# Will this change to a Trainium2 kernel pass its check?

The kernel runs 3 model parts in a row (swinl, fnetl, tinyllama) on the 8 cores of one Trainium2 chip. It is written with Tile and Bass and kept as a source tree under src/, which a build step joins into one file. The check builds it, runs it in the instruction-level simulator with the race detector on, and compares the outputs with a reference. The source before the change passes.

## The change

~~~diff
--- a/src/swinl/load.py
+++ b/src/swinl/load.py
@@ -9,10 +9,10 @@
     width = src.shape[1]
     view = bass.AP(src, heads[0] * width + c.POS - 127 - P, [[1, 32], [width, len(heads)], [1, c.BIAS]])
     return [(tile, tile[0:32, :, :], view)]
-def spread_bias(net, i):
+def spread_bias(net, i, on_act):
     bias = net[f"s_bias{i}"]
     for a in range(1, 4):
-        copy = net.nc.scalar.copy if a == 3 else net.nc.vector.tensor_copy
+        copy = net.nc.scalar.copy if a in on_act else net.nc.vector.tensor_copy
         copy(bias[32 * a : 32 * a + 32, :, 0 : 3 * P], bias[0:32, :, 32 * a : 32 * a + 3 * P])
 def load_qkv(net):
     return [load for w in (c.WK, c.WQ, c.WV) for load in w.loads(net)]
--- a/src/swinl/run.py
+++ b/src/swinl/run.py
@@ -9,16 +9,16 @@
 def start(net, stream):
     first, early, late, _ = net.vec.groups
     qkv = s_load.load_qkv(net)
-    stream.issue("first", s_load.load_x(net) + qkv)
-    stream.issue("bias", first.loads(net) + s_load.load_bias(net, 0) + early.loads(net) + s_load.load_bias(net, 1), queue=net.nc.scalar)
+    net.read_core([ENG.PE, ENG.DVE, ENG.Pool])
+    stream.issue("first", s_load.load_x(net) + qkv[:1] + early.loads(net) + qkv[1:])
+    stream.issue("bias", first.loads(net) + s_load.load_bias(net, 0) + s_load.load_bias(net, 1), queue=net.nc.scalar)
     build_zeros(net)
-    net.read_core([ENG.PE, ENG.DVE, ENG.Pool])
     build_first(net)
     preload(net, ACT.Exp)
     s_load.clear_rows(net)
     stream.issue("attention", s_load.load_wo(net) + s_load.load_rows(net) + late.loads(net))
     stream.issue("mlp", s_load.load_mlp(net))
-    warm(net, 9)
+    warm(net, 11)
     s_qkv.norm_in(net, lambda: first.turn(net))
     build_rest(net)
     net.nc.gpsimd.memset(net.tile("t_got")[:], 0.0)
@@ -28,8 +28,8 @@
     s_qkv.turn_in(net)
     for j in range(3):
         s_qkv.project_k(net, j, lambda: j or early.turn(net))
-    for i in range(2):
-        s_load.spread_bias(net, i)
+    s_load.spread_bias(net, 0, ())
+    s_load.spread_bias(net, 1, (2, 3))
     for j in range(2):
         s_qkv.project_q(net, j)
     s_qkv.project_v(net, 0)
~~~

## Review

The diff reorders the loads in start, moves read_core ahead of them and gives spread_bias a new argument. This reading of src/swinl/run.py asks what stands around both hunks: which engines get work before and after the moved lines, and what the stream and net.vec.groups are in the caller.

~~~text
$ cat -n src/swinl/run.py | sed -n '1,75p'
1	from src.common.banks import ALL_BANKS
2	from src.common.base import ACT, ENG
3	from src.common.consts import build_first, build_rest, build_zeros
4	from src.common.filler import warm
5	from src.common.tables import preload
6	from src.fnetl import load as f_load
7	from src.swinl import attend, load as s_load, mlp as s_mlp, proj as s_proj, qkv as s_qkv
8	from src.tinyllama import config as t_config, load as t_load, mlp as t_mlp
9	def start(net, stream):
10	    first, early, late, _ = net.vec.groups
11	    qkv = s_load.load_qkv(net)
12	    stream.issue("first", s_load.load_x(net) + qkv)
13	    stream.issue("bias", first.loads(net) + s_load.load_bias(net, 0) + early.loads(net) + s_load.load_bias(net, 1), queue=net.nc.scalar)
14	    build_zeros(net)
15	    net.read_core([ENG.PE, ENG.DVE, ENG.Pool])
16	    build_first(net)
17	    preload(net, ACT.Exp)
18	    s_load.clear_rows(net)
19	    stream.issue("attention", s_load.load_wo(net) + s_load.load_rows(net) + late.loads(net))
20	    stream.issue("mlp", s_load.load_mlp(net))
21	    warm(net, 9)
22	    s_qkv.norm_in(net, lambda: first.turn(net))
23	    build_rest(net)
24	    net.nc.gpsimd.memset(net.tile("t_got")[:], 0.0)
25	def swin(net, stream):
26	    ex = net.ex
27	    _, early, late, last = net.vec.groups
28	    s_qkv.turn_in(net)
29	    for j in range(3):
30	        s_qkv.project_k(net, j, lambda: j or early.turn(net))
31	    for i in range(2):
32	        s_load.spread_bias(net, i)
33	    for j in range(2):
34	        s_qkv.project_q(net, j)
35	    s_qkv.project_v(net, 0)
36	    net.banks.use(range(2))
37	    attend.soften(net, 0, 0)
38	    s_qkv.project_q(net, 2)
39	    attend.soften(net, 0, 1)
40	    s_qkv.project_v(net, 1)
41	    attend.soften(net, 0, 2)
42	    mixes = f_load.load_mix(net)
43	    stream.issue("cos", f_load.load_rows(net) + last.loads(net) + mixes[:2])
44	    steps = [(t, g) for t in range(2) for g in range(4)]
45	    for i, (t, g) in enumerate(steps):
46	        turned = attend.turn(net, t, g)
47	        if i + 3 < len(steps):
48	            attend.soften(net, *steps[i + 3])
49	        if (t, g) == (1, 2):
50	            stream.issue("sin", mixes[2:] + f_load.load_mlp(net), gate=turned)
51	        warm(net, g < 2)
52	        if g == 3:
53	            attend.mix(net, t)
54	            if t == 0:
55	                s_proj.peer_tokens(net)
56	                ex.swap("att", net["s_att_in"][:], net["s_att"][:])
57	                s_proj.residual_in(net)
58	    net.banks.use(ALL_BANKS)
59	    preload(net, ACT.Gelu_apprx_tanh)
60	    stream.issue("gate", t_load.load_gate(net))
61	    late.turn(net)
62	    s_proj.own_tokens(net)
63	    warm(net, 9)
64	    s_proj.norm_mid(net)
65	    warm(net, 2)
66	    ex.swap("h2", net["s_h2_in"][:], net["s_h2T"][:])
67	    t_mlp.clear(net, t_config.BLOCKS[:1])
68	    stream.issue("down_0", t_load.load_down(net, t_config.BLOCKS[:1]))
69	    s_mlp.up(net, 1)
70	    s_mlp.own(net, 0)
71	    last.turn(net)
72	    net.nc.gpsimd.memset(net.tile("f_pq")[:], 0.0)
73	    s_mlp.up(net, 0)
74	    for n in range(2):
75	        s_mlp.partial(net, n)
~~~

The lines showed that stream.issue at lines 12 and 13 passes the names "first" and "bias", the latter on net.nc.scalar, and that early is turned inside project_k at line 30. From those calls, this grep over src asks where issue, loads, turn, read_core and spread_bias are defined and who else calls spread_bias.

~~~text
$ grep -rnE 'def (issue|loads|turn|read_core|spread_bias|warm|load_x|turn_in|project_k|norm_in|soften|build_zeros|build_first|wait|load_bias)\b|spread_bias|s_bias|class .*(Stream|Vec)' src
src/swinl/config.py:19:    "swinl_pos_bias": ("hbm", None), "swinl_w_o": ("hbm", None),
src/swinl/plan.py:12:        add(f"s_bias{i}", [P, len(heads), c.BIAS], BF, "s_load", "s_attn")
src/swinl/run.py:32:        s_load.spread_bias(net, i)
src/swinl/attend.py:15:        bias = net[f"s_bias{i}"][:, head - c.BIAS_HEADS[i][0], ds(half * P, 2 * P)]
src/swinl/attend.py:20:def soften(net, t, g):
src/swinl/attend.py:29:def turn(net, t, g):
src/swinl/load.py:4:def load_x(net):
src/swinl/load.py:7:def load_bias(net, i):
src/swinl/load.py:8:    tile, src, heads = net.tile(f"s_bias{i}"), net.ins["swinl_pos_bias"], c.BIAS_HEADS[i]
src/swinl/load.py:12:def spread_bias(net, i):
src/swinl/load.py:13:    bias = net[f"s_bias{i}"]
src/swinl/qkv.py:13:def norm_in(net, between):
src/swinl/qkv.py:22:def turn_in(net):
src/swinl/qkv.py:29:def project_k(net, j, between):
src/common/filler.py:5:def warm(net, n):
src/common/stream.py:3:class Stream:
src/common/stream.py:7:    def issue(self, name, loads, gate=None, queue=None):
src/common/consts.py:13:def build_zeros(net):
src/common/consts.py:15:def build_first(net):
src/common/vectors.py:2:class Vectors:
src/common/vectors.py:17:    def loads(self, net):
src/common/vectors.py:26:    def turn(self, net):
src/common/vectors.py:42:class VectorSet:
src/common/weights.py:26:    def loads(self, net):
src/common/exchange.py:19:    def turn(self, name, got, sent):
src/common/exchange.py:21:    def wait(self, name, count, *buffers, block=False):
src/common/net.py:10:    def read_core(self, engines=None):
src/fnetl/load.py:16:def build_first(net, i):
~~~

The grep placed Stream at src/common/stream.py line 3 and spread_bias with its one caller at run.py line 32. Hazards so far: a load's semaphore count or queue order, early rows turned too soon, bias bands copied on the wrong engine, and read_core ahead of the loads. How does stream.py's issue pick queues and signal completion?

~~~text
$ cat -n src/common/stream.py | sed -n '1,40p'
1	from src.common.order import after
2	RING = 16
3	class Stream:
4	    def __init__(self, net):
5	        self.net, self.turn = net, 0
6	        self.ring = [net.tc.alloc_semaphore(f"weights_{i}") for i in range(RING)]
7	    def issue(self, name, loads, gate=None, queue=None):
8	        tc, queue = self.net.tc, queue or self.net.nc.sync
9	        for lo in range(0, len(loads), RING):
10	            done = {}
11	            with tc.tile_critical(name=f"load_{name}_{lo}", done=done):
12	                section = tc.active_crit_inst
13	                for tile, dst, src in loads[lo : lo + RING]:
14	                    sem = self.ring[self.turn % RING]
15	                    self.turn += 1
16	                    queue.dma_start(dst, src).then_inc(sem, 16)
17	                    done[(sem, 16)] = [tile[:]]
18	            if gate is not None:
19	                after(tc, section, gate, f"stream batch {name} is gated")
~~~

The grep in src also placed Vectors at src/common/vectors.py line 2, with loads at line 17 and turn at line 26. The diff moves the loads of early from net.nc.scalar to net.nc.sync, the default in stream.py line 8. Which tiles do loads write, which bank does turn use, and do the groups share one tile or rows?

~~~text
$ cat -n src/common/vectors.py | sed -n '1,60p'
1	from src.common.base import BF, F32, P
2	class Vectors:
3	    def __init__(self, group, row=(), tile=()):
4	        self.group, self.row, self.tile, self.at, n = group, row, tile, {}, 0
5	        for name, length in [*tile, *row]:
6	            assert length % P == 0
7	            self.at[name] = (n, length // P)
8	            n += length // P
9	        self.turned = sum(length // P for _, length in tile)
10	        self.n = n
11	    def plan(self, plan, first, last):
12	        if self.tile:
13	            plan.add(self.group + "_raw", [P, P], BF, first, last)
14	        if self.row:
15	            plan.add(self.group + "_row", [P, self.n - self.turned], BF, first, last)
16	        plan.add(self.group + "_cols", [P, self.n], F32, first, last)
17	    def loads(self, net):
18	        out = []
19	        for name, _ in self.row:
20	            row, (r, k) = net.tile(self.group + "_row"), self.at[name]
21	            out.append((row, row[:, r - self.turned : r - self.turned + k], net.ins[name].rearrange("(p k) -> p k", p=P)))
22	        for name, _ in self.tile:
23	            raw, (r, k) = net.tile(self.group + "_raw"), self.at[name]
24	            out.append((raw, raw[r : r + k, :], net.ins[name].rearrange("(a b) -> a b", b=P)))
25	        return out
26	    def turn(self, net):
27	        nc, cols = net.nc, net.tile(self.group + "_cols")
28	        if self.row:
29	            nc.vector.tensor_copy(cols[:, self.turned :], net[self.group + "_row"][:, : self.n - self.turned])
30	        if self.turned:
31	            bank = net.banks.bf16(P)
32	            nc.tensor.transpose(bank[:, : self.turned], net[self.group + "_raw"][: self.turned, :],
33	                                net["ident"][: self.turned, : self.turned])
34	            nc.vector.tensor_copy(cols[:, : self.turned], bank[:, : self.turned])
35	    def col(self, net, name, j=0):
36	        r, k = self.at[name]
37	        assert j < k
38	        return net[self.group + "_cols"][:, r + j : r + j + 1]
39	    def cols(self, net, name):
40	        r, k = self.at[name]
41	        return net[self.group + "_cols"][:, r : r + k]
42	class VectorSet:
43	    def __init__(self, *groups):
44	        self.groups = groups
45	        self.of = {name: g for g in groups for name in g.at}
46	    def plan(self, plan, first, last):
47	        for g in self.groups:
48	            g.plan(plan, first, last)
49	    def col(self, net, name, j=0):
50	        return self.of[name].col(net, name, j)
51	    def cols(self, net, name):
52	        return self.of[name].cols(net, name)
~~~

The grep in src also showed s_bias read at src/swinl/attend.py line 15 and soften at line 20. For the hazard that a band of s_bias is read before its copy, which engine reads the bias there, over which partitions and columns, and does anything but Tile order it?

~~~text
$ cat -n src/swinl/attend.py | sed -n '1,50p'
1	from src.common.base import ACT, ALU, AX, P, ds
2	from src.common.colnorm import widen
3	from src.common.filler import warm
4	from src.common.turns import transpose_blocks
5	from src.swinl import config as c
6	GROUPS = [[(0, 0), (1, 0), (0, 1), (1, 1)], [(0, 2), (1, 2), (0, 3), (1, 3)], [(2, 0), (2, 1)], [(2, 2), (2, 3)]]
7	PLACE = {4 * chunk + i: (g, s) for g, heads in enumerate(GROUPS) for s, (chunk, i) in enumerate(heads)}
8	def slots(g):
9	    return [(s, 4 * chunk + i, chunk, i) if len(GROUPS[g]) == 4 else (2 * s, 4 * chunk + i, chunk, i)
10	            for s, (chunk, i) in enumerate(GROUPS[g])]
11	def scores(net, t, g, out):
12	    nc, half = net.nc, net.own if t == 0 else net.peer
13	    for s, head, _, _ in slots(g):
14	        i = head // len(c.BIAS_HEADS[0])
15	        bias = net[f"s_bias{i}"][:, head - c.BIAS_HEADS[i][0], ds(half * P, 2 * P)]
16	        nc.tensor.matmul(out[:, s, :], net["flip"][:], bias, start=s % 2 == 0, stop=False, skip_group_check=True)
17	    for s, _, chunk, i in sorted(slots(g), key=lambda x: (x[2], x[3])):
18	        rows = slice(32 * i, 32 * i + 32)
19	        nc.tensor.matmul(out[:, s, :], net["s_qT"][rows, chunk, t], net["s_kT"][rows, chunk], start=False, stop=True, skip_group_check=True)
20	def soften(net, t, g):
21	    nc, nmax, p = net.nc, net.tile(f"s_nmax{t}"), net.tile(f"s_p{g}")
22	    two = net.banks.two(4, 2 * P)
23	    scores(net, t, g, two)
24	    each, (chunk, i) = len(GROUPS[g]) // 2, GROUPS[g][0]
25	    out = nmax[:].rearrange("p (ch i) -> p i ch", i=4)[:, i : i + 2, chunk : chunk + each]
26	    nc.vector.tensor_reduce(out, two[:].rearrange("p (b s) r -> p b s r", b=2)[:, :, :each], AX.X, ALU.max, negate=True)
27	    for j, (s, head, _, _) in enumerate(slots(g)):
28	        nc.scalar.activation(p[:, j].rearrange("p a b -> p (a b)"), two[:, s, :], ACT.Exp, bias=nmax[:, head : head + 1])
29	def turn(net, t, g):
30	    nc, p, pT, n = net.nc, net[f"s_p{g}"], net.tile(f"s_pT{g}"), 2 * len(GROUPS[g])
31	    bank = net.banks.bf16(n, P)
32	    transpose_blocks(nc, bank, [p[:, i // 2, i % 2, :] for i in range(n)], net["ident"])
33	    return (nc.scalar.copy if (t, g) == (0, 1) else nc.vector.tensor_copy)(pT[:].rearrange("p h r t -> p (h r) t"), bank[:])
34	def mix(net, t):
35	    nc, inv, m, out = net.nc, net.tile(f"s_sum{t}"), net.tile(f"s_mix{t}"), net.tile(f"s_mixT{t}")
36	    bank = net.banks.f32(c.HEADS, c.HD + 1)
37	    for head in range(c.HEADS):
38	        g, s = PLACE[head]
39	        for r in range(2):
40	            nc.tensor.matmul(bank[:, head, :], net[f"s_pT{g}"][:, s, r], net["s_v"][:, r, head, :], start=r == 0, stop=r == 1)
41	    warm(net, 3)
42	    nc.vector.reciprocal(inv[:], bank[:, :, c.HD])
43	    nc.vector.tensor_tensor(m[:].rearrange("p (h e) -> p h e", e=c.HD), bank[:, :, 0 : c.HD],
44	                            inv[:].unsqueeze(2).broadcast_to([P, c.HEADS, c.HD]), ALU.mult)
45	    bank = net.banks.bf16(c.KC, P)
46	    transpose_blocks(nc, bank, [m[:, j * P : (j + 1) * P] for j in range(c.KC)], net["ident"])
47	    warm(net, 2)
48	    nc.vector.tensor_tensor(out[:], bank[:], widen(net.vec.cols(net, "swinl_b_v"), P), ALU.add)
~~~

The grep in src placed read_core at src/common/net.py line 10, which the diff moves ahead of both issue calls. For the hazard that an engine or queue blocks or a core register is read early, what does read_core emit, and how does net handle tiles and indexing?

~~~text
$ cat -n src/common/net.py | sed -n '1,60p'
1	from src.common.arena import Arena
2	from src.common.banks import Banks
3	class Net:
4	    def __init__(self, tc, ins, outs, plan):
5	        self.tc, self.nc, self.ins, self.outs = tc, tc.nc, ins, outs
6	        self.arena = Arena(tc, plan)
7	        self.banks = Banks(tc)
8	        self.t = {}
9	        self.first = {}
10	    def read_core(self, engines=None):
11	        self.pid = self.nc.partition_id(engines)
12	        self.own = self.pid % 2
13	        self.peer = 1 - self.own
14	    def __getitem__(self, name):
15	        return self.t[name]
16	    def tile(self, name):
17	        if name not in self.t:
18	            self.t[name] = self.arena.tile(name)
19	        return self.t[name]
20	    def close(self):
21	        self.banks.close()
22	        self.arena.close()
~~~

stream.py lines 9 to 17 cut a batch at RING 16 and take semaphores in turn; vectors.py gives one load per name; scores reads all partitions of s_bias in a PE matmul; partition_id is what read_core calls. Open: ring reuse, early rows, arena slots, warm's bank. From the lists in start, how many loads have x, qkv, first and early?

~~~text
$ grep -rnE 'Vectors?(Set)?\(|^ *(early|first|late|last|vec) *=|load_x|W[KQV]\b|def loads|out\.append|_raw\b|"(swinl|fnetl)_[a-z0-9_]+", [A-Za-z0-9_. *]+\)|BIAS_HEADS =|s_x"|"swinl_x"' src
src/swinl/proj.py:24:        x = net["s_x"][:, ds(net.own, 1), cols].rearrange("p a n -> p (a n)")
src/swinl/config.py:14:BIAS_HEADS = (range(0, 8), range(8, 12))
src/swinl/config.py:16:    "swinl_x": (("core_a", "core_b"), None),
src/swinl/config.py:22:FIRST = dict(row=[("swinl_g_a", D), ("swinl_b_a", D)])
src/swinl/config.py:23:EARLY = dict(tile=[("swinl_b_k", C), ("swinl_b_q", C), ("swinl_b_v", C)])
src/swinl/config.py:24:LATE = dict(row=[("swinl_g_m", D), ("swinl_b_m", D), ("swinl_b_up", H)])
src/swinl/config.py:25:WQ = Weight("s_wq", "swinl_w_q", KD, C, 6, major="row")
src/swinl/config.py:26:WK = Weight("s_wk", "swinl_w_k", KD, C, 6, major="row")
src/swinl/config.py:27:WV = Weight("s_wv", "swinl_w_v", KD, C, 6, major="row")
src/swinl/mlp.py:13:        return lambda bank: nc.scalar.activation(hid[:, n, :], bank[:], ACT.Gelu_apprx_tanh, bias=net.vec.col(net, "swinl_b_up", n))
src/swinl/plan.py:5:    add("s_x", [P, 2, c.D], BF, "s_load", "s_proj")
src/swinl/plan.py:6:    for w in (c.WQ, c.WK, c.WV):
src/swinl/run.py:12:    stream.issue("first", s_load.load_x(net) + qkv)
src/swinl/load.py:4:def load_x(net):
src/swinl/load.py:5:    tile = net.tile("s_x")
src/swinl/load.py:6:    return [(tile, tile[:], net.ins["swinl_x"].rearrange("(t p) n -> p t n", p=P))]
src/swinl/load.py:18:    return [load for w in (c.WK, c.WQ, c.WV) for load in w.loads(net)]
src/swinl/qkv.py:14:    nc, x, hn = net.nc, net["s_x"], net.tile("s_hn")
src/swinl/qkv.py:32:    accumulate(nc, bank[:], [(c.WK.at(net, k, cols), hT[:, k]) for k in range(c.KD)])
src/swinl/qkv.py:34:    nc.scalar.activation(kT[:, j], bank[:], ACT.Identity, bias=net.vec.col(net, "swinl_b_k", j))
src/swinl/qkv.py:38:    accumulate(nc, bank[:], [(c.WQ.at(net, k, cols), hT[:, k]) for k in range(c.KD)])
src/swinl/qkv.py:41:                                net.vec.col(net, "swinl_b_q", j), c.SCALE, ALU.add, ALU.mult)
src/swinl/qkv.py:46:    accumulate(nc, bank[:], [(hT[:, k, t], c.WV.at(net, k)) for k in range(c.KD)])
src/schedule.py:29:    vec = VectorSet(Vectors("vf", **s_config.FIRST), Vectors("va", **s_config.EARLY), Vectors("vb", **s_config.LATE), Vectors("vc", tile=f_config.VECTORS + t_config.VECTORS))
src/common/vectors.py:13:            plan.add(self.group + "_raw", [P, P], BF, first, last)
src/common/vectors.py:17:    def loads(self, net):
src/common/vectors.py:21:            out.append((row, row[:, r - self.turned : r - self.turned + k], net.ins[name].rearrange("(p k) -> p k", p=P)))
src/common/vectors.py:23:            raw, (r, k) = net.tile(self.group + "_raw"), self.at[name]
src/common/vectors.py:24:            out.append((raw, raw[r : r + k, :], net.ins[name].rearrange("(a b) -> a b", b=P)))
src/common/vectors.py:32:            nc.tensor.transpose(bank[:, : self.turned], net[self.group + "_raw"][: self.turned, :],
src/common/weights.py:26:    def loads(self, net):
src/tinyllama/mlp.py:32:    first = [(i, w, net.banks.f32(c.T)) for i in range(2) for w in (c.WG, c.WU)]
src/build.py:194:        out.append(f"# ---- {name}")
src/fnetl/norm.py:45:        out.append((at, rows, p, slot))
src/fnetl/config.py:15:VECTORS = [("fnetl_g_a0", D), ("fnetl_b_a0", D), ("fnetl_b_m0up", H), ("fnetl_b_m0down", D), ("fnetl_g_b0", D), ("fnetl_b_b0", D)]
src/fnetl/mlp.py:12:        out, bias = hid[:, j, :].rearrange("p (r t) -> p r t", r=8), net.vec.col(net, "fnetl_b_m0up", j)
src/fnetl/mlp.py:25:                             bias=net.vec.col(net, "fnetl_b_m0up", j))
src/fnetl/mlp.py:35:                last = i == each - 1 and j == c.KH - 1
src/fnetl/load.py:8:        out.append((tile, tile[:], net.ins[f"fnetl_{name}_t"].rearrange("(i p) s -> p i s", p=P)))
~~~

The grep gave one x load, two first loads (config.py line 22), three early loads (line 23, group "va" in schedule.py line 29), and qkv from three Weights of argument 6; their load counts were not shown. How many loads does weights.py line 26 produce for each, and are its tiles separate?

~~~text
$ cat -n src/common/weights.py | sed -n '1,50p'
1	from src.common.base import BF, P
2	class Weight:
3	    def __init__(self, name, source, tiles, cols, step, major="tile", rest=0, first=0):
4	        self.name, self.source, self.tiles, self.cols, self.step = name, source, tiles, cols, step
5	        self.major, self.rest, self.block = major, rest, slice(first, first + cols)
6	        self.parts = [(k, min(k + step, tiles)) for k in range(0, tiles, step)]
7	    def plan(self, plan, born, dies):
8	        for i, (lo, hi) in enumerate(self.parts):
9	            plan.add(f"{self.name}.{i}", [P, hi - lo, self.cols], BF, born, dies)
10	        if self.rest:
11	            plan.add(f"{self.name}.rest", [P, 1, self.cols], BF, born, dies)
12	    def view(self, net, lo, hi):
13	        full = net.ins[self.source][0 : self.tiles * P, self.block]
14	        return full.rearrange("(k p) n -> p k n" if self.major == "tile" else "(p k) n -> p k n", p=P)[:, lo:hi, :]
15	    def clear(self, net):
16	        net.nc.gpsimd.memset(net.tile(f"{self.name}.rest")[self.rest :, 0, :], 0.0)
17	    def load(self, net, i):
18	        if i == len(self.parts):
19	            tile = net.tile(f"{self.name}.rest")
20	            return tile, tile[0 : self.rest, 0, :], net.ins[self.source][self.tiles * P :, self.block]
21	        lo, hi = self.parts[i]
22	        tile = net.tile(f"{self.name}.{i}")
23	        return tile, tile[:], self.view(net, lo, hi)
24	    def chunks(self, net):
25	        return [net[f"{self.name}.{i}"] for i in range(len(self.parts))]
26	    def loads(self, net):
27	        return [self.load(net, i) for i in range(len(self.parts) + bool(self.rest))]
28	    def at(self, net, k, cols=slice(None)):
29	        if k == self.tiles:
30	            return net[f"{self.name}.rest"][:, 0, cols]
31	        return net[f"{self.name}.{k // self.step}"][:, k % self.step, cols]
~~~

weights.py lines 6, 22 and 27 answer: a Weight of step 6 without a rest has one load, with its own SBUF tile, for each part of up to 6, so three qkv loads if KD is 6, which no line has shown yet. Then first plus bias stays 11, under RING. From stream.py line 11: how does the library treat done counts and reused semaphores in tile_critical?

~~~text
$ grep -rnE 'tile_critical|\bdone\b.*(sem|wait|count|None|dict)|crit.*(sem|wait)|def partition_id' lib/concourse
(library or docs, not printed)
~~~

The grep pointed to lib/concourse/tile_rust.pyi lines 849 to 854 for tile_critical and its done argument, without saying how counts are kept. The hazard is a ring semaphore met by another increment. What do the lines there say on done, on reuse of a semaphore by a later section, and on which engines wait?

~~~text
$ cat -n lib/concourse/tile_rust.pyi | sed -n '849,925p'
(library or docs, not printed)
~~~

Lines 849 to 854 of tile_rust.pyi gave the signature and no rule for counts, so reuse of ring semaphores stays open. Its argument done, from stream.py line 11, leads to the docs: what do the pages say about how readers wait on a done semaphore and about a later section that takes it again?

~~~text
$ grep -rnE 'done=|\bdone\b.*(semaphore|section|count)|semaphore.*(reuse|reused|again|cumulative)' docs
(library or docs, not printed)
~~~

The grep pointed to docs/trainium-docs/programming-models/02-tile.md, lines 118 to 160: done values count from a section's entry, sections may share a semaphore, and a tile listed under more than one key is done once every one of those values is reached. What do these lines say about who waits before a shared semaphore is incremented again, and across queues?

~~~text
$ cat -n docs/trainium-docs/programming-models/02-tile.md | sed -n '118,176p'
(library or docs, not printed)
~~~

02-tile.md lines 153 and 157 answer for sections with done=: the body's increment of a listed semaphore is held back while the section before it has counts outstanding there (line 174 excepts increments from other cores), and later code that depends on what the body did with a listed tile is held until that tile's value is reached. Ring reuse is closed. Still open are the arena's placement, warm's bank, and what partition_id emits. Does the check agree that the changed kernel passes?

## Verdict

1. The change moves the "va" loads from net.nc.scalar to net.nc.sync behind the first weight, moves read_core ahead of the loads, reassigns bias copies between DVE and Activation, and lengthens one warm.
2. Early rows: stream.py line 17 lists each load's tile under its semaphore. vectors.py lines 22 to 24 write va_raw in separate row ranges, and the Tile page takes a tile listed under more than one key as done once every one of those values is reached. The transpose at lines 32 and 33 therefore waits for all three loads on either queue.
3. Ring semaphores: the order of use changes, and a later batch can take one again from another queue. For sections with done=, the page (lines 147 and 157) counts listed values from the section's entry and holds back the body's increment of a listed semaphore while the section before it has counts outstanding there; line 174 excepts increments from other cores, and line 168 asks that the listed values be true. This risk weighs most; it is closed, even if a batch is cut at 16.
4. Bias: load.py lines 12 to 16 write partitions 32 to 127 through ordinary engine instructions on one tile. attend.py lines 15 and 16 read all partitions on PE. Source and target partitions are disjoint, columns are unchanged, and copy and matmul name the same tile whichever engine copies; the order between them is left to Tile.
5. read_core still precedes the uses of net.own in attend.py line 12; what partition_id emits was not read.
6. Arena placement and warm's bank were not read and stay open; a failure there is weighed as unlikely.

Forecast: passes.

## The check

~~~text
tile_stack_swinl_fnetl_tinyllama.py: 40 modules, 1280 lines
Relative error of output 0 in the simulator: 4.279e-03
Relative error of output 1 in the simulator: 5.220e-03
Relative error of output 2 in the simulator: 6.718e-03
1 passed
~~~

## What the pass rests on

The check passed, with errors of 4.279e-03 to 6.718e-03, so the forecast held. Safety rests likely on done listing va_raw under each of its three semaphores, from stream.py line 17. Which value has KD in src/swinl/config.py, so that the place of the three loads within the batch can be counted?

~~~text
$ grep -rnE '\bKD\b|\bD\b *=|^P *=|\bP, |\bC\b *=|D, .*=' src/swinl/config.py
2:D, HID = 768, 3072
4:C = HEADS * HD
5:KD = D // 128
25:WQ = Weight("s_wq", "swinl_w_q", KD, C, 6, major="row")
26:WK = Weight("s_wk", "swinl_w_k", KD, C, 6, major="row")
27:WV = Weight("s_wv", "swinl_w_v", KD, C, 6, major="row")
29:WU = Weight("s_wu", "swinl_w_up", KD, H, 2, major="row")
30:WD = Weight("s_wd", "swinl_w_down", KH, D, 3, major="row")
~~~

KD is 768 // 128 = 6 (config.py lines 2 and 5), so each of WK, WQ and WV is one load of step 6. In "first" the loads begin with s_x, s_wk.0, then three of va_raw as numbers 3, 4 and 5. Does the kernel fail if numbers 4 and 5 list no tile?

stream.py line 17 lists va_raw under each of the three semaphores of its loads, so the PE transpose in vectors.py lines 32 and 33 waits until all three row ranges have landed. With the second and third keys emptied, the tile counts as finished when the swinl_b_k load lands. The transpose also reads the rows of swinl_b_q and swinl_b_v, whose DMA writes nothing then orders before it. The race detector should report a data race between DMA write and PE read.

~~~diff
--- a/src/common/stream.py
+++ b/src/common/stream.py
@@ -14,7 +14,7 @@
                     sem = self.ring[self.turn % RING]
                     self.turn += 1
                     queue.dma_start(dst, src).then_inc(sem, 16)
-                    done[(sem, 16)] = [tile[:]]
+                    done[(sem, 16)] = [] if self.turn in (4, 5) else [tile[:]]
             if gate is not None:
                 after(tc, section, gate, f"stream batch {name} is gated")
 
~~~

The build accepts the patch, and the run ends in a data race: the race detector names the PE transpose's read of va_raw against the DMA write of swinl_b_q or swinl_b_v.

~~~text
tile_stack_swinl_fnetl_tinyllama.py: 40 modules, 1280 lines
E   concourse.bass_interp.WorkerRaceCondition: Worker process crashed during simulation: 1 (exit code 1), 2 (exit code 1), 3 (exit code 1), 4 (exit code 1), 5 (exit code 1), 6 (exit code 1), 7 (exit code 1), 8 (exit code 1)
E   Worker 1 raised bass_rust.RaceCondition: Single-core race (core 0)
E   READ(va_raw_111) without proper synchronization with prior op WRITE(va_raw_111) that updates weights_3 to 16, but this READ only waited on weights_3 >= 0. The prior op is SDMA packets on HWDGE queue of SP (qSPDynamicHW) engines 0,1,2 (#3 on engine 0).
E   Prior Instruction I-117 :  SP DMACopy out=[dt.bfloat16@va_raw_111_set+384:[[128, 3], [1, 128]]] in=[dt.bfloat16@swinl_b_q_set:[[128, 3], [1, 128]]] queue=qSPDynamicHW mode=Copy oob_is_err=True cce_op=AluOpType.bypass single_packet=False ant_dge_precooked=True  update:S[weights_3]+=16 layer=timed_kernel
E   Current Instruction I-4761 :  PE Ldweights wait:S[weights_2]>=16 in=[dt.bfloat16@va_raw_111_set:[[128, 9], [1, 128]]] is_transpose=True tile_size=(32, 128) tile_position=(0, 0)  layer=timed_kernel
E   Prior WRITE AP: PhysicalAccessPattern(ap=[[128, 3], [1, 128]], offset=384, dtype=dt.bfloat16, dynamic_ap_info=None, memref='va_raw_111', memsetref='va_raw_111_set', shape_register=None, bass_ap=None)
E   Current READ AP: PhysicalAccessPattern(ap=[[128, 9], [1, 128]], offset=0, dtype=dt.bfloat16, dynamic_ap_info=None, memref='va_raw_111', memsetref='va_raw_111_set', shape_register=None, bass_ap=None)
E   Shadow view of prior WRITE:20
E   Shadow view of current READ:117
E   Prior Instruction Traceback:
E     File "test_sim_stack_swinl_fnetl_tinyllama.py", line 1161, in test_tile_stack_swinl_fnetl_tinyllama
E       _rtest()
E     File "test_sim_stack_swinl_fnetl_tinyllama.py", line 867, in test_tile_stack_swinl_fnetl_tinyllama
E       _ret = tile_stack_swinl_fnetl_tinyllama_kernel(tc, ins, outs)
E     File "src/main.py:8, in tile_stack_swinl_fnetl_tinyllama_kernel
E       schedule__run(tc, ins, outs)
E     File "src/schedule.py:35, in schedule__run
E       swinl_run__start(net, stream)
E     File "src/swinl/run.py:13, in swinl_run__start
E       stream.issue("first", swinl_load__load_x(net) + qkv[:1] + early.loads(net) + qkv[1:])
E     File "src/common/stream.py:16, in issue
E       queue.dma_start(dst, src).then_inc(sem, 16)
E   Current Instruction Traceback:
E     File "test_sim_stack_swinl_fnetl_tinyllama.py", line 1161, in test_tile_stack_swinl_fnetl_tinyllama
E       _rtest()
E     File "test_sim_stack_swinl_fnetl_tinyllama.py", line 867, in test_tile_stack_swinl_fnetl_tinyllama
E       _ret = tile_stack_swinl_fnetl_tinyllama_kernel(tc, ins, outs)
E     File "src/main.py:8, in tile_stack_swinl_fnetl_tinyllama_kernel
E       schedule__run(tc, ins, outs)
E     File "src/schedule.py:37, in schedule__run
E       swinl_run__swin(net, stream)
E     File "src/swinl/run.py:30, in swinl_run__swin
E       swinl_qkv__project_k(net, j, lambda: j or early.turn(net))
E     File "src/swinl/qkv.py:33, in swinl_qkv__project_k
E       between()
E     File "src/swinl/run.py:30, in <lambda>
E       swinl_qkv__project_k(net, j, lambda: j or early.turn(net))
E     File "src/common/vectors.py:32, in turn
E       nc.tensor.transpose(bank[:, : self.turned], net[self.group + "_raw"][: self.turned, :],
E   caused by RuntimeError: in instruction I-4761: OpDebugInfo(OpDebugInfoData { op_name: None, tensorizer_id: None, filename: Some("tile_stack_swinl_fnetl_tinyllama.py"), lineno: Some(306), bass_funcname: Some("common_vectors__Vectors.turn"), kernel_name: Some("test_tile_stack_swinl_fnetl_tinyllama:timed_kernel"), 
E   (The other workers' errors are in this exception's `raised`, and on stderr.)
1 failed
~~~

## Why

In the changed kernel, the three `va_raw` loads in "first" run on `net.nc.sync`, each with its own semaphore, and `src/common/stream.py` line 17 lists the tile in `done` under each. The passing run agrees with this. With the listings of loads 4 and 5 emptied, the PE read in `Vectors.turn` (`src/common/vectors.py` line 32) waited for `weights_2` >= 16 but only for `weights_3` >= 0, and the race detector reported RaceCondition against the `swinl_b_q` write. The runs do not isolate the bias copies, the earlier `read_core`, the longer `warm` or the reuse of ring semaphores.

Where several DMAs filled row ranges of one tile and one PE transpose read them all, the kernel held with the tile listed under every load's semaphore, and raced with two listings missing.

Read before the verdict: src/swinl/run.py:1-75, src/common/stream.py:1-40, src/common/vectors.py:1-60, src/swinl/attend.py:1-50, src/common/net.py:1-60, src/common/weights.py:1-50, lib/concourse/tile_rust.pyi:849-925, docs/trainium-docs/programming-models/02-tile.md:118-176.
